# Will this change to a Trainium2 kernel pass its check?

The kernel runs 3 model parts in a row (unet, rnnt, qwen05) on the 8 cores of one Trainium2 chip. It is written with Tile and Bass and kept as a source tree under src/, which a build step joins into one file. The check builds it, runs it in the instruction-level simulator with the race detector on, and compares the outputs with a reference. The source before the change passes.

## The change

~~~diff
--- a/src/common/matmul.py
+++ b/src/common/matmul.py
@@ -6,5 +6,6 @@
             k.stream.open(last)
     return last
 def wide(k, outs, w, x, tiles, width):
-    return [accumulate(k, out, ((x[:, t, :], w[:, t, b * width : (b + 1) * width]) for t in range(tiles))) for b, out in enumerate(outs)]
+    terms = lambda b: ((x[:, t, :], w[:, t, b * width : (b + 1) * width]) for t in range(tiles))
+    return [accumulate(k, out, terms(b)) for b, out in enumerate(outs)]
 
--- a/src/qwen05/layer.py
+++ b/src/qwen05/layer.py
@@ -30,6 +30,7 @@
         during(i, "up a")
         mixed.run(k, b, w, norm.Beside(k, p, b, 2 * i + 1))
         up.run(k, p, a, w, LAST)
+        during(i, "up a, last")
         for t in range(2):
             down.run(k, a, w, t)
         up.run(k, p, b, w, FIRST)
--- a/src/rnnt/layer.py
+++ b/src/rnnt/layer.py
@@ -10,8 +10,9 @@
 def steps(k, p, y, yrows, during):
     first.run(k, p)
     drive.run(k, p, y, yrows)
-    during()
+    during("drive")
     lstm.run(k, p)
+    during("steps")
 def mlp(k, p, halves, during):
     xs, parts = [h.x for h in halves], {}
     for uses in (project.uses(k, p), up.uses(k, p), down.uses(k, p, xs), dict(pe=[p.w_in])):
@@ -21,7 +22,7 @@
         project.emit(k, s, p)
         fill.emit(k, k.arena.banks(6), p.w_in, cf.FILL[0])
         down.emit(k, s, p, xs, up.emit(k, s, p))
-    during()
+    during("mlp")
     fill.run(k, k.arena.pairs[3], p.w_in, cf.FILL[1])
 def send(k, p):
     down.send(k, p)
--- a/src/rnnt/load.py
+++ b/src/rnnt/load.py
@@ -15,8 +15,11 @@
     loads += [whole(t, ins[n][:, :]) for t, n in zip(p.hc, ("h0", "c0"))]
     return [loads]
 def second(k, p):
-    return [matrix(p.w_back, k.group("rnnt_")["w_back"])]
+    ins = k.group("rnnt_")
+    return [matrix(p.w_back, ins["w_back"])]
 def third(k, p):
     ins = k.group("rnnt_")
-    return [matrix(w, ins[n]) for w, n in ((p.w_o, "w_o"), (p.w_up, "w_mup"), (p.w_down, "w_mdown"))]
+    return [matrix(p.w_o, ins["w_o"]), matrix(p.w_up, ins["w_mup"])]
+def fourth(k, p):
+    return [matrix(p.w_down, k.group("rnnt_")["w_mdown"])]
 
--- a/src/rnnt/lstm.py
+++ b/src/rnnt/lstm.py
@@ -7,11 +7,11 @@
     for bank, (m0, m1) in zip(cf.BANKS[i % 2], cf.GROUPS):
         k.nc.tensor.matmul(
             k.arena.banks(bank)[:, 0 : (m1 - m0) * 16], lhsT=k.c.ident32[:], rhs=p.drive[:, i, m0:m1, :].rearrange("p m s -> p (m s)"), start=True, stop=False)
-def recur(k, p, state, bank, m0, m1):
+def recur(k, p, state, bank, m0, m1, gate):
     ps = k.arena.banks(bank)
     for m in range(m0, m1):
         out = ps[:, (m - m0) * 16 : (m - m0) * 16 + 16]
-        mm = matmul.accumulate(k, out, ((p.w_back[:, t, m * 128 : m * 128 + 128], state(t)) for t in range(cf.KT)), start=False, stop=m == m1 - 1)
+        mm = matmul.accumulate(k, out, ((p.w_back[:, t, m * 128 : m * 128 + 128], state(t)) for t in range(cf.KT)), start=False, stop=m == m1 - 1, gate=gate and m == 0)
     return mm
 def run(k, p):
     nc, v, a, pairs = k.nc, k.nc.vector, k.nc.scalar, k.arena.pairs
@@ -24,7 +24,7 @@
             state = (lambda t: p.trail[:, t, i * 16 - 16 : i * 16]) if i else (lambda t: p.state0[:, t * 16 : t * 16 + 16])
             if i:
                 s.pe.wait(s.dve, 4 * i)
-            ready = [s.pe.up(recur(k, p, state, bank, m0, m1)) for bank, (m0, m1) in zip(banks, cf.GROUPS)]
+            ready = [s.pe.up(recur(k, p, state, bank, m0, m1, i == cf.STEPS - 1)) for bank, (m0, m1) in zip(banks, cf.GROUPS)]
             if i < cf.STEPS - 1:
                 preload(k, p, i + 1)
             infor, cand, outg = (k.arena.banks(b) for b in banks)
--- a/src/schedule.py
+++ b/src/schedule.py
@@ -20,29 +20,37 @@
             send(unet_load.second(k, u) + rnnt_load.w_in(k, r, 0, 2))
             qwen_tables.fixed(k, q)
         elif stage == "conv2":
-            send(unet_load.third(k, u) + qwen_load.vectors(k, q) + rnnt_load.w_in(k, r, 2, 3))
+            send(unet_load.third(k, u))
         elif stage == "heads":
-            send(rnnt_load.first(k, r) + rnnt_load.w_in(k, r, 3, 5) + rnnt_load.second(k, r))
+            send(rnnt_load.w_in(k, r, 2, 5) + rnnt_load.second(k, r) + rnnt_load.first(k, r))
+    def in_rnnt(stage):
+        if stage == "drive":
+            send(rnnt_load.third(k, r))
+        elif stage == "steps":
+            send(rnnt_load.fourth(k, r))
+        elif stage == "mlp":
+            send(qwen_load.vectors(k, q) + qwen_load.attention(k, w[0], 0))
     def in_qwen(i, stage):
         if stage == "start":
             qwen_tables.loaded(k, q)
         elif i == 0 and stage == "columns":
             rnnt_layer.send(k, r)
         elif i == 0 and stage == "project a":
-            send(qwen_load.mlp(k, w[1], 1))
+            send(qwen_load.mlp(k, w[0], 0))
         elif i == 0 and stage == "up a":
             k.store(1, r.slots, range(4))
             send(qwen_load.attention(k, w[1], 1))
+        elif i == 0 and stage == "up a, last":
+            send(qwen_load.mlp(k, w[1], 1))
     with tc.manual_schedule(), k.x.open(u.shared + r.shared + q.shared, MOVES):
         send(unet_load.first(k, u))
         k.table("Silu")
         unet_layer.run(k, u, in_unet)
-        send(rnnt_load.third(k, r))
         k.table("Sigmoid")
-        rnnt_layer.steps(k, r, u.y, u.yrows, lambda: send(qwen_load.attention(k, w[0], 0)))
+        rnnt_layer.steps(k, r, u.y, u.yrows, in_rnnt)
         k.table("Exp")
         k.store(0, u.slots, range(6))
-        rnnt_layer.mlp(k, r, q.halves, lambda: send(qwen_load.mlp(k, w[0], 0)))
+        rnnt_layer.mlp(k, r, q.halves, in_rnnt)
         qwen_layer.run(k, q, w, r.sums, in_qwen)
         for h in q.halves:
             k.store(2, h.slots, h.tiles)
~~~

## Review

The diff moves rnnt and qwen weight loads between stages in src/schedule.py. Which lines define send, the stage order, MOVES and the arguments of the open call around the hunk?

~~~text
$ cat -n src/schedule.py | sed -n '1,60p'
1	from src.common.kernel import Kernel
2	from src.qwen05 import layer as qwen_layer
3	from src.qwen05 import load as qwen_load
4	from src.qwen05 import plan as qwen_plan
5	from src.qwen05 import tables as qwen_tables
6	from src.rnnt import layer as rnnt_layer
7	from src.rnnt import load as rnnt_load
8	from src.rnnt import plan as rnnt_plan
9	from src.unet import layer as unet_layer
10	from src.unet import load as unet_load
11	from src.unet import plan as unet_plan
12	MOVES = 49
13	def run(tc, ins, outs):
14	    k = Kernel(tc, ins, outs)
15	    u, r, q = unet_plan.Plan(k), rnnt_plan.Plan(k), qwen_plan.Plan(k)
16	    w = [qwen_plan.Weights(k, i) for i in range(2)]
17	    send = k.stream.send
18	    def in_unet(stage):
19	        if stage == "conv1":
20	            send(unet_load.second(k, u) + rnnt_load.w_in(k, r, 0, 2))
21	            qwen_tables.fixed(k, q)
22	        elif stage == "conv2":
23	            send(unet_load.third(k, u) + qwen_load.vectors(k, q) + rnnt_load.w_in(k, r, 2, 3))
24	        elif stage == "heads":
25	            send(rnnt_load.first(k, r) + rnnt_load.w_in(k, r, 3, 5) + rnnt_load.second(k, r))
26	    def in_qwen(i, stage):
27	        if stage == "start":
28	            qwen_tables.loaded(k, q)
29	        elif i == 0 and stage == "columns":
30	            rnnt_layer.send(k, r)
31	        elif i == 0 and stage == "project a":
32	            send(qwen_load.mlp(k, w[1], 1))
33	        elif i == 0 and stage == "up a":
34	            k.store(1, r.slots, range(4))
35	            send(qwen_load.attention(k, w[1], 1))
36	    with tc.manual_schedule(), k.x.open(u.shared + r.shared + q.shared, MOVES):
37	        send(unet_load.first(k, u))
38	        k.table("Silu")
39	        unet_layer.run(k, u, in_unet)
40	        send(rnnt_load.third(k, r))
41	        k.table("Sigmoid")
42	        rnnt_layer.steps(k, r, u.y, u.yrows, lambda: send(qwen_load.attention(k, w[0], 0)))
43	        k.table("Exp")
44	        k.store(0, u.slots, range(6))
45	        rnnt_layer.mlp(k, r, q.halves, lambda: send(qwen_load.mlp(k, w[0], 0)))
46	        qwen_layer.run(k, q, w, r.sums, in_qwen)
47	        for h in q.halves:
48	            k.store(2, h.slots, h.tiles)
~~~

The lines showed the stages, MOVES = 49 and the open call over u.shared, r.shared and q.shared, and that send is k.stream.send, not its body. What do all lines of src/common/stream.py say on gates, counts and waits?

~~~text
$ grep -rnE . src/common/stream.py
1:from typing import NamedTuple
2:RING = 4
3:class Load(NamedTuple):
4:    tensor: object
5:    out: object
6:    source: object
7:def whole(tensor, source):
8:    return Load(tensor, tensor[:], source)
9:class Stream:
10:    def __init__(self, k):
11:        self.tc, self.queue = k.tc, k.nc.sync
12:        self.ring = [k.tc.alloc_semaphore(f"load{i}") for i in range(RING)]
13:        self.gate, self.opened, self.turn = k.tc.alloc_semaphore("gate"), 0, 0
14:    def open(self, inst):
15:        inst.then_inc(self.gate, 1)
16:        self.opened += 1
17:    def send(self, groups):
18:        done, counts = {}, {}
19:        with self.tc.tile_critical(done=done):
20:            if self.opened:
21:                self.queue.wait_ge(self.gate, self.opened)
22:            for group in groups:
23:                sem = self.ring[self.turn % RING]
24:                self.turn += 1
25:                if counts.get(sem):
26:                    self.queue.wait_ge(sem, counts[sem])
27:                for load in group:
28:                    self.queue.dma_start(out=load.out, in_=load.source).then_inc(sem, 16)
29:                counts[sem] = counts.get(sem, 0) + 16 * len(group)
30:                done[(sem, counts[sem])] = [t[:] for t in {load.tensor.name: load.tensor for load in group}.values()]
~~~

The lines showed send waits on gate for opened, takes ring semaphores by turn modulo 4, and restarts counts at zero in each send. Where in src/ are gate= and stream.open written?

~~~text
$ grep -rnE 'gate|stream|\.opened|during\(|clear|tile_critical|alloc_semaphore|def (place|alloc|tile|open|close)' src
src/main.py:5:def tile_stack_unet_rnnt_qwen05_kernel(tc, ins, outs):
src/qwen05/layer.py:15:    during(0, "start")
src/qwen05/layer.py:19:            during(i, "columns")
src/qwen05/layer.py:21:        during(i, "project a")
src/qwen05/layer.py:30:        during(i, "up a")
src/qwen05/project.py:21:            s.act.wait(s.pe, s.pe.up(matmul.accumulate(k, ps, ((wt[:, t, :], h.ht[:, t, :]) for t in range(cf.KT)), gate=j == 0)))
src/qwen05/plan.py:9:        self.gate, self.up = put(f"q{i}_wg", [128, 7, cf.HID], BF16), put(f"q{i}_wu", [128, 7, cf.HID], BF16)
src/qwen05/up.py:11:    pe, both = [w.gate, w.up, h.ht, *pairs], [*pairs, *p.sg]
src/qwen05/up.py:21:            for b, wt in enumerate((w.gate, w.up)):
src/qwen05/up.py:23:                s.pe.up(matmul.accumulate(k, ps[0:n, b, 0 : cf.HALF], terms, gate=m == b == 0))
src/qwen05/load.py:2:from src.common.stream import Load, whole
src/qwen05/load.py:17:    groups = [[whole(t, ins[n][i].rearrange(TILES, p=128))] for t, n in ((w.gate, "w_gate"), (w.up, "w_up"))]
src/schedule.py:17:    send = k.stream.send
src/common/stream.py:12:        self.ring = [k.tc.alloc_semaphore(f"load{i}") for i in range(RING)]
src/common/stream.py:13:        self.gate, self.opened, self.turn = k.tc.alloc_semaphore("gate"), 0, 0
src/common/stream.py:14:    def open(self, inst):
src/common/stream.py:15:        inst.then_inc(self.gate, 1)
src/common/stream.py:16:        self.opened += 1
src/common/stream.py:19:        with self.tc.tile_critical(done=done):
src/common/stream.py:20:            if self.opened:
src/common/stream.py:21:                self.queue.wait_ge(self.gate, self.opened)
src/common/order.py:4:        self.engine, self.sem, self.n = engine, tc.alloc_semaphore(name), 0
src/common/order.py:28:    with k.tc.tile_critical(done=done):
src/common/matmul.py:1:def accumulate(k, out, terms, start=True, stop=True, gate=False):
src/common/matmul.py:5:        if gate and n == 0:
src/common/matmul.py:6:            k.stream.open(last)
src/common/exchange.py:8:    def open(self, outs, moves):
src/common/attend.py:31:            peaks[n] = s.dve.up(nc.vector.tensor_reduce(out=w[:, 0:1], in_=view, axis=AX.XY, op=ALU.max, negate=True))
src/common/kernel.py:6:from src.common import stream
src/common/kernel.py:13:        self.stream, self.pid = stream.Stream(self), self.nc.sync.partition_id()
src/rnnt/drive.py:14:                mm = matmul.accumulate(k, ps[:, m * 64 : m * 64 + 64], ((p.w_in[:, t, at : at + 128], x[:, t, 0 : cf.ROWS]) for t in range(cf.KT)), gate=m0 == m == 0)
src/rnnt/layer.py:13:    during()
src/rnnt/layer.py:24:    during()
src/rnnt/up.py:13:    k.stream.open(turn.blocks(k, banks(3), tiles[:1], n))
src/rnnt/load.py:1:from src.common.stream import Load, whole
src/unet/layer.py:11:    during("conv1")
src/unet/layer.py:14:    during("conv2")
src/unet/layer.py:18:    during("heads")
src/unet/project.py:29:                    k.stream.open(mm)
src/unet/conv.py:13:                    k.stream.open(mm)
(44 lines in all)
~~~

The same lines of src/common/stream.py pass done to tile_critical and leave open what resets the ring semaphores. Which lines in lib/ define tile_critical and how it treats the done dictionary?

~~~text
$ grep -rnE 'def tile_critical|\bdone\b|def manual_schedule' lib/concourse
(library or docs, not printed)
~~~

Gate openers are in both drive.py and rnnt/up.py, unet/conv.py and unet/project.py, and the qwen project and up steps. The library search pointed to lib/concourse/tile_rust.pyi lines 849 to 854 for tile_critical. Who waits for done, and are its semaphores cleared?

~~~text
$ cat -n lib/concourse/tile_rust.pyi | sed -n '849,905p'
(library or docs, not printed)
~~~

The stub gave the signature and not who waits or what is cleared. The diff loads w_o, w_up, w_down, hc and the qwen vectors and attention weights at new times. Where are these and their neighbours placed in memory?

~~~text
$ grep -rnE 'put\(|def put|put =|place|shared|offset|at=|[^a-z]region|w_down|w_o\b|w_up|state0|\.hc\b' src
src/qwen05/plan.py:5:        put = k.arena.region(f"qwen weights {i}")
src/qwen05/plan.py:7:        self.q, self.k, self.v = (put(f"q{i}_w{n}", [128, 7, 128], BF16) for n in "qkv")
src/qwen05/plan.py:8:        self.o = put(f"q{i}_wo", [128, 7, cf.C], BF16)
src/qwen05/plan.py:9:        self.gate, self.up = put(f"q{i}_wg", [128, 7, cf.HID], BF16), put(f"q{i}_wu", [128, 7, cf.HID], BF16)
src/qwen05/plan.py:10:        self.down = put(f"q{i}_wd", [128, 5, cf.C], BF16)
src/qwen05/plan.py:12:    def __init__(self, put, first, shared, slots, g):
src/qwen05/plan.py:15:        self.x, self.h = put(name("x"), [cf.ROWS, cf.C], F32), put(name("h"), [cf.ROWS, cf.C], BF16)
src/qwen05/plan.py:16:        self.sq, self.norm = put(name("sq"), [cf.ROWS, cf.C], BF16), put(name("norm"), [cf.ROWS, 8], F32)
src/qwen05/plan.py:18:        self.ht = put(name("ht"), [128, 7, cf.HALF], BF16)
src/qwen05/plan.py:19:        self.raw = [put(name(f"raw{i}"), [128, cf.HALF], BF16) for i in range(2)]
src/qwen05/plan.py:20:        self.t1 = [put(name(f"t1{i}"), [128, cf.HALF], BF16) for i in range(2)]
src/qwen05/plan.py:21:        self.t2 = [put(name(f"t2{i}"), [128, cf.HALF], BF16) for i in range(2)]
src/qwen05/plan.py:22:        self.q, self.k = put(name("q"), [128, cf.HALF], BF16), put(name("k"), [128, cf.HALF], BF16)
src/qwen05/plan.py:23:        self.v = put(name("v"), [128, 2, 128], BF16)
src/qwen05/plan.py:24:        self.soft = put(name("soft"), [128, 4, 4], F32)
src/qwen05/plan.py:25:        self.mix = [put(name(f"mix{t}"), [128, 128], BF16) for t in range(2)]
src/qwen05/plan.py:26:        self.mixes, self.mixt = shared(name("mixes"), [cf.ROWS, 8, 128], BF16), put(name("mixt"), [128, 7, cf.ROWS], BF16)
src/qwen05/plan.py:27:        self.hid = put(name("hid"), [128, 5, cf.HALF], BF16)
src/qwen05/plan.py:28:        self.part = [put(name(f"part{t}"), [128, cf.C], BF16) for t in range(2)]
src/qwen05/plan.py:29:        self.parts = [shared(name(f"parts{t}"), [128, cf.C], BF16) for t in range(2)]
src/qwen05/plan.py:31:        self.shared = [*self.hrows, self.mixes, *self.parts, self.slots]
src/qwen05/plan.py:34:        put = k.arena.region("tables")
src/qwen05/plan.py:35:        self.mask, self.perm = put("q_mask", [128, 128], BF16), put("q_perm", [128, 128], BF16)
src/qwen05/plan.py:36:        self.same, self.fold = put("q_same", [128, 16], F32), put("q_fold", [128, 2, cf.ROWS], BF16)
src/qwen05/plan.py:37:        self.cos, self.sin = put("q_cos", [128, cf.T], BF16), put("q_sin", [128, cf.T], BF16)
src/qwen05/plan.py:38:        self.gains = put("q_gains", [cf.ROWS, 4, cf.C], BF16)
src/qwen05/plan.py:39:        self.bv = put("q_bv", [128, 2, 128], BF16)
src/qwen05/plan.py:40:        self.rows, self.cols = put("q_rows", [4, 128], BF16), put("q_cols", [128, 4], F32)
src/qwen05/plan.py:41:        put = k.arena.region("angles")
src/qwen05/plan.py:42:        self.angles = [put(f"q_angle{i}", [128, 4, 32], BF16) for i in range(2)]
src/qwen05/plan.py:43:        self.angles4 = [put(f"q_angle4{i}", [128, 4, 4, 32], BF16) for i in range(2)]
src/qwen05/plan.py:44:        places = [k.arena.region(f"qwen half {g}") for g in range(2)]
src/qwen05/plan.py:45:        put = places[1]
src/qwen05/plan.py:46:        self.p = [put(f"q_p{i}", [128, 512], BF16) for i in range(2)]
src/qwen05/plan.py:47:        self.pt = [put(f"q_pt{i}", [128, 512], BF16) for i in range(2)]
src/qwen05/plan.py:48:        self.sg = [put(f"q_sg{i}", [128, cf.HALF], F32) for i in range(2)]
src/qwen05/plan.py:49:        others = [k.arena.region(f"qwen {name}") for name in ("first", "shared", "slots")]
src/qwen05/plan.py:50:        self.halves = [Half(place, *others, g) for g, place in enumerate(places)]
src/qwen05/plan.py:51:        self.shared = [t for h in self.halves for t in h.shared]
src/qwen05/load.py:13:        out.append(Load(w.o, w.o[64 * j : 64 * j + 64, :, :], ins["w_o"][i, 448 * j : 448 * j + 448, :].rearrange("(r d) c -> d r c", d=64)))
(139 lines in all)
~~~

Qwen tiles come from named arena regions, and the printed part shows no offsets; rnnt placements were cut off. From k.arena.region, which bytes does each region name cover, and what does src/common set as bounds?

~~~text
$ grep -rnE . src/common/arena.py
1:from concourse import mybir
2:F32, BF16 = mybir.dt.float32, mybir.dt.bfloat16
3:BYTES = {F32: 4, BF16: 2}
4:BANK = 512
5:KB = 1024
6:SIZE = 207 * KB + 512
7:REGIONS = {
8:    "consts": (0, 1.75),
9:    "tables": (1.75, 12.5),
10:    "unet weights": (12.5, 27.5),
11:    "rnnt rows": (12.5, 15.25),
12:    "qwen first": (15.25, 22.5),
13:    "rnnt weights": (27.5, 109),
14:    "unet gathers": (54, 62),
15:    "unet convs": (62, 68.5),
16:    "qwen weights 1": (27.5, 70.5),
17:    "qwen half 0": (70.75, 97.75),
18:    "qwen shared": (97.75, 109),
19:    "qwen half 1": (109, 141.5),
20:    "unet work": (109, 145.5),
21:    "rnnt work": (109, 141.5),
22:    "rnnt vectors": (145.5, 151.5),
23:    "rnnt slots": (141.5, 151.75),
24:    "unet slots": (151.75, 161.75),
25:    "qwen weights 0": (162, 205),
26:    "zeros": (162, 164),
27:    "angles": (205, 207.5),
28:    "qwen slots": (162, 190),
29:}
30:class Arena:
31:    def __init__(self, tc):
32:        self.nc = tc.nc
33:        self.slab = self.nc.alloc_sbuf_tensor("arena", [128, SIZE], mybir.dt.uint8)
34:        self.base = self.nc.sbuf_base - SIZE
35:        self.pairs = [self.nc.alloc_psum_tensor(f"banks{i}", [128, 2, BANK], F32) for i in range(4)]
36:    def banks(self, n):
37:        return self.pairs[n // 2][:, n % 2, :]
38:    def region(self, name):
39:        return Region(self, *(int(kb * KB) for kb in REGIONS[name]))
40:class Region:
(49 lines in all)
~~~

Arena lines place qwen weights 0 at 162 to 205 KB and w[1] at 27.5 to 70.5 inside rnnt weights, with most moved loads now later. Open is reuse of ring counts from zero. What do docs say about tile_critical done semaphores, clearing and reuse?

~~~text
$ grep -rnE 'done=|`done`|tile_critical.*(semaphore|clear|reuse|zero)|reset.*semaphore|semaphore.*(reset|cleared|back to (zero|0))' docs
(library or docs, not printed)
~~~

The search pointed to docs/trainium-docs/programming-models/02-tile.md lines 118 to 175; line 147 counts listed values from the section's entry. What does a section with done wait for, and what keeps increments of two sections on one shared semaphore apart?

~~~text
$ cat -n docs/trainium-docs/programming-models/02-tile.md | sed -n '134,176p'
(library or docs, not printed)
~~~

For a section with done=, page 02-tile.md says that listed values count from its entry, that increments of a listed semaphore follow the count of the section before, and that body accesses wait for earlier ones on the same tensors. Unshown is who reads the moved rnnt weights. Which rnnt lines place and use them, hc and w_back?

~~~text
$ grep -rnE 'w_o|w_up|w_down|w_back|\.hc|region\(|put\(|\.run\(|order\.|def uses|fill\.|handshake|k\.x\.' src/rnnt
src/rnnt/drive.py:8:    with order.section(k, pe=[p.w_in, x, *pairs[:2]], dve=[p.drive, p.cols, p.xb, xrows, p.bias, *pairs[:2]]) as s:
src/rnnt/down.py:6:def uses(k, p, xs):
src/rnnt/down.py:8:    return dict(pe=[p.w_down, p.hid, pair], act=[p.sums, p.hn, p.yrows], dve=[pair, p.xb, p.yrows, *xs], pool=[*xs, p.yrows])
src/rnnt/down.py:14:    done = [s.pe.up(mm) for mm in matmul.wide(k, outs, p.w_down, p.hid, cf.UP, cf.HALF)]
src/rnnt/down.py:28:    with order.section(k, dve=[p.yrows, p.yout]) as s:
src/rnnt/down.py:30:    k.x.gather(p.slots[:], p.yout[:], "R t c -> S t R c")
src/rnnt/first.py:7:    with order.section(k, pe=[p.rows, *p.hc, k.c.ident, *pairs[2:]], dve=[p.cols, p.state0, p.cell, *pairs[2:]]) as s:
src/rnnt/first.py:9:        for rows, out, bank in ((p.hc[0], p.state0, 5), (p.hc[1], p.cell, 6)):
src/rnnt/lstm.py:14:        mm = matmul.accumulate(k, out, ((p.w_back[:, t, m * 128 : m * 128 + 128], state(t)) for t in range(cf.KT)), start=False, stop=m == m1 - 1)
src/rnnt/lstm.py:20:    with order.section(k, pe=[p.w_back, p.drive, p.state0, p.trail, k.c.ident32, *pairs], act=act, dve=dve) as s:
src/rnnt/layer.py:11:    first.run(k, p)
src/rnnt/layer.py:12:    drive.run(k, p, y, yrows)
src/rnnt/layer.py:14:    lstm.run(k, p)
src/rnnt/layer.py:20:    with order.section(k, **parts) as s:
src/rnnt/layer.py:22:        fill.emit(k, k.arena.banks(6), p.w_in, cf.FILL[0])
src/rnnt/layer.py:25:    fill.run(k, k.arena.pairs[3], p.w_in, cf.FILL[1])
src/rnnt/project.py:6:def uses(k, p):
src/rnnt/project.py:8:    return dict(pe=[p.w_o, p.trail, pair], act=[], dve=[pair, p.xb, p.stats, p.mv, p.w, p.x1, p.hn], pool=[p.w, k.c.neg_half])
src/rnnt/project.py:12:    done = [s.pe.up(mm) for mm in matmul.wide(k, outs, p.w_o, p.trail, cf.KT, cf.HALF)]
src/rnnt/plan.py:6:        put = k.arena.region("rnnt weights")
src/rnnt/plan.py:7:        self.w_in, self.w_back = put("r_win", [128, 5, 2560], BF16), put("r_wback", [128, 5, 2560], BF16)
src/rnnt/plan.py:8:        self.w_o = put("r_wo", [128, 5, 640], BF16)
src/rnnt/plan.py:9:        self.w_up, self.w_down = put("r_wup", [128, 5, 1280], BF16), put("r_wdown", [128, 10, 640], BF16)
src/rnnt/plan.py:10:        put = k.arena.region("rnnt vectors")
src/rnnt/plan.py:11:        self.rows, self.cols = put("r_rows", [COUNT, 128], BF16), put("r_cols", [128, COUNT], F32)
src/rnnt/plan.py:12:        self.bias = put("r_bias", [64, 2, 640], BF16)
src/rnnt/plan.py:13:        self.hc = [put("r_h0", [16, 640], BF16), put("r_c0", [16, 640], BF16)]
src/rnnt/plan.py:14:        put = k.arena.region("rnnt rows")
src/rnnt/plan.py:15:        self.yrows, self.yout = put("r_yrows", [64, 640], BF16), put("r_yout", [64, 640], BF16)
src/rnnt/plan.py:16:        put = k.arena.region("rnnt work")
src/rnnt/plan.py:17:        self.state0, self.cell = put("r_state0", [128, 80], BF16), put("r_cell", [128, 80], F32)
src/rnnt/plan.py:18:        self.drive = put("r_drive", [128, 4, 20, 16], F32)
src/rnnt/plan.py:19:        self.sig, self.sigo = put("r_sig", [128, 160], F32), put("r_sigo", [128, 80], F32)
src/rnnt/plan.py:20:        self.cand, self.out = put("r_cand", [128, 80], F32), put("r_out", [128, 80], F32)
src/rnnt/plan.py:21:        self.fc, self.ig = put("r_fc", [128, 80], F32), put("r_ig", [128, 80], F32)
src/rnnt/plan.py:22:        self.trail = put("r_trail", [128, 5, 64], BF16)
src/rnnt/plan.py:23:        self.xb, self.x1 = put("r_xb", [64, 2, 320], F32), put("r_x1", [64, 2, 320], F32)
src/rnnt/plan.py:24:        self.stats, self.mv, self.w = put("r_stats", [64, 2, 6], F32), put("r_mv", [64, 2], F32), put("r_w", [64, 4], F32)
src/rnnt/plan.py:25:        self.sums = put("r_sums", [64, 2], F32)
src/rnnt/plan.py:26:        self.hn, self.h = put("r_hn", [64, 640], BF16), put("r_h", [128, 5, 64], BF16)
(48 lines in all)
~~~

Plan lines with the 27.5 KB start show w_down ends inside qwen shared (97.75 to 109), which other cores may fill. From k.x.gather and k.x.open in the diff's neighbourhood, what in exchange.py makes a sender wait for the receiver's earlier work?

~~~text
$ grep -rnE . src/common/exchange.py
1:from contextlib import contextmanager
2:GROUPS = [list(range(8))]
3:RING = 8
4:class Exchange:
5:    def __init__(self, k):
6:        self.k, self.used, self.sent = k, 0, []
7:    @contextmanager
8:    def open(self, outs, moves):
9:        with self.k.tc.collective(replica_groups=GROUPS, shared_outs=[t[:] for t in outs], sems=RING + moves) as self.cc:
10:            yield
11:            for i in range(max(0, len(self.sent) - RING), len(self.sent)):
12:                self.read(i)
13:        assert self.used == moves, self.used
14:    def read(self, i):
15:        self.cc.wait_inc(self.cc.sems[i % RING], self.k.nc.gpsimd.remote_dma_broadcast_local_sem_inc, acquire_for_writing=[self.sent[i]], block_collective=True)
16:    def send(self, dst, src, sem, pattern):
17:        if len(self.sent) >= RING:
18:            self.read(len(self.sent) - RING)
19:        local = self.cc.sems[len(self.sent) % RING]
20:        self.sent.append(src)
21:        return self.cc.remote_dma_broadcast_einops(dst, src, remote_sem=sem, local_sem=local, **pattern)
22:    def gather(self, out, in_, pattern, hold=False):
23:        self.move([(out, in_)], hold, repeat=pattern)
24:    def scatter(self, out, in_, pattern):
25:        self.move([(out, in_)], rearrange=pattern)
26:    def move(self, moves, hold=False, **pattern):
27:        sem = self.cc.sems[RING + self.used]
28:        self.used += 1
29:        count = sum(self.send(dst, src, sem, pattern) for dst, src in moves)
30:        self.cc.wait_inc(sem, count, acquire=[dst for dst, _ in moves], block_collective=hold)
~~~

No handshake per move is written in exchange.py; it opens one collective and sums counts, so the order against w_down stays open. Vectors, attention and w[0].mlp now arrive later. Do any qwen lines read them ahead of their send?

~~~text
$ grep -rnE 'during\(|fill|\.run\(|gather|scatter|w\.(gate|up|down)\b|^def (fixed|loaded|vectors|mlp|attention)|[pq]\.(perm|gains|bv|rows|cols|angles|cos|mask)\b' src/qwen05
src/qwen05/down.py:6:    with order.section(k, pe=[h.hid, w.down, ps], act=[ps, h.part[i]], dve=[ps, h.part[i]]) as s:
src/qwen05/down.py:9:            terms = ((h.hid[0:n, m, i * 128 : i * 128 + 128], w.down[0:n, m, cols]) for m, (_, n) in enumerate(cf.HT))
src/qwen05/down.py:12:    k.x.scatter(h.parts[i][:], h.part[i][:], "R (S s) c -> S (R s) c")
src/qwen05/norm.py:15:        self.act, self.dve, self.pool = [], [h.x, h.norm, p.gains], [h.norm, k.c.neg_half]
src/qwen05/norm.py:28:            done = s.dve.up(v.scalar_tensor_tensor(out=h.h[:], in0=h.x[:], scalar=n[:, 4:5], in1=self.p.gains[:, self.gain, :], op0=ALU.mult, op1=ALU.mult))
src/qwen05/norm.py:40:        k.x.gather(out[:], h.h[16 * i : 16 * i + 16, :], "R s c -> S (R s) c")
src/qwen05/layer.py:14:        norm.run(k, p, h, 0, sums)
src/qwen05/layer.py:15:    during(0, "start")
src/qwen05/layer.py:18:            columns.run(k, a)
src/qwen05/layer.py:19:            during(i, "columns")
src/qwen05/layer.py:20:        project.run(k, p, a, w, turned=True)
src/qwen05/layer.py:21:        during(i, "project a")
src/qwen05/layer.py:23:            fold.run(k, p, b, 2 * i)
src/qwen05/layer.py:24:        heads.run(k, p, a)
src/qwen05/layer.py:25:        project.run(k, p, b, w)
src/qwen05/layer.py:26:        mixed.run(k, a, w)
src/qwen05/layer.py:27:        heads.run(k, p, b, norm.Beside(k, p, a, 2 * i + 1))
src/qwen05/layer.py:29:        up.run(k, p, a, w, FIRST)
src/qwen05/layer.py:30:        during(i, "up a")
src/qwen05/layer.py:31:        mixed.run(k, b, w, norm.Beside(k, p, b, 2 * i + 1))
src/qwen05/layer.py:32:        up.run(k, p, a, w, LAST)
src/qwen05/layer.py:34:            down.run(k, a, w, t)
src/qwen05/layer.py:35:        up.run(k, p, b, w, FIRST)
src/qwen05/layer.py:36:        fold.run(k, p, a, 2 if i == 0 else None)
src/qwen05/layer.py:38:            finish.run(k, a)
src/qwen05/layer.py:39:        up.run(k, p, b, w, LAST)
src/qwen05/layer.py:41:        down.run(k, b, w, 0)
src/qwen05/layer.py:43:            columns.run(k, a)
src/qwen05/layer.py:44:        down.run(k, b, w, 1)
src/qwen05/layer.py:45:    fold.run(k, p, b)
src/qwen05/layer.py:46:    finish.run(k, b)
src/qwen05/tables.py:7:def fixed(k, p):
src/qwen05/tables.py:9:    with order.section(k, pool=[p.mask, p.perm, p.fold, k.c.ident, k.c.ident32, p.same]) as s:
src/qwen05/tables.py:10:        s.pool.up(g.memset(p.mask[:], 0.0))
src/qwen05/tables.py:12:            s.pool.up(g.tensor_copy(p.perm[:, b * 32 : b * 32 + 32], k.c.ident[:, (b ^ 1) * 32 : (b ^ 1) * 32 + 32]))
src/qwen05/tables.py:19:        s.pool.up(g.affine_select(out=p.mask[:], in_=p.mask[:], pattern=[[-1, 128]], compare_op=ALU.is_ge, fill=cf.MASKED, base=0, channel_multiplier=1))
src/qwen05/tables.py:22:def loaded(k, p):
src/qwen05/tables.py:24:    dve = [p.cols, *p.angles, *p.angles4, p.cos, p.sin, *pairs[2:]]
src/qwen05/tables.py:25:    with order.section(k, pe=[p.rows, k.c.ident, *p.angles4, *pairs[2:]], dve=dve) as s:
src/qwen05/tables.py:26:        s.dve.wait(s.dve, columns.to_columns(k, s, p.cols[:], p.rows[:], 7))
(65 lines in all)
~~~

The printed lines show norm.run reading gains at layer.py:14 after the mlp-stage send, tables.loaded after start, and no fill in them; 25 of 65 lines were cut. The remote writes to qwen shared are likely, not fully, closed. Does the changed kernel pass?

## Verdict

1. The change sends part of w_in, w_o, w_up, w_down, the qwen vectors, the loads of w[0] and w[1].mlp later, some of them by several stages, adds one gate opener in lstm.run, and rewrites wide with b bound per call.
2. Late reads: w_o and w_up go out before project and up; w_down goes out after lstm.run and before down.py:14. Vectors precede norm.run (layer.py:14) and tables.loaded; w[0].mlp precedes the up stage. w[1].mlp is sent in layer 0. Closed for the printed readers.
3. Gate: recur opens it once, at m == 0 of the last step. stream.py:21 waits for openings already traced, so the wait needs no later work. The w_down send precedes the mlp section. No cycle is seen.
4. Ring: turn shifts, and counts restart per send. For a semaphore listed in done=, as send lists its ring semaphores, page 02-tile.md says that Tile raises each wait_ge of the body on it by what the semaphore has already counted when the section begins, and that an increment is held back until the count of the section before is complete; stream.py:25-26 waits on reuse inside a send. Closed.
5. Overwrites: w[1] at 27.5 to 70.5 KB covers w_in and part of w_back, whose readers are traced earlier; its loads come no earlier than before the change.
6. The heaviest risk is other cores writing qwen shared (97.75 to 109 KB) over w_down (96.25 to 108.75). PE reads w_down in mlp before this core contributes rows in norm.py:40, and the load finishes before that read. Where hrows lies was not read, so this stays open, likely safe.

Forecast: passes.

## The check

~~~text
tile_stack_unet_rnnt_qwen05.py: 50 modules, 1357 lines
Relative error of output 0 in the simulator: 2.676e-03
Relative error of output 1 in the simulator: 3.648e-03
Relative error of output 2 in the simulator: 4.122e-03
1 passed
~~~

## What the pass rests on

The check passed with output errors between 0.0026 and 0.0042, but a pass does not say why. The choice tried here is the trace place of the w_down send, ahead of the mlp section. Does the check catch down's reads of w_down when that send is traced behind them?

The new fourth load fills w_down in the steps stage, which is traced before rnnt mlp, so Tile can make the matmuls of src/rnnt/down.py line 14 wait for the listed load value. With the same load sent in the mlp stage instead, it is traced behind those matmuls, and Tile has no earlier write of w_down for them to wait on. PE should then read w_down before anything has filled it; no region printed for earlier use covers 96.25 to 108.75 KB except rnnt weights itself.

~~~diff
--- a/src/schedule.py
+++ b/src/schedule.py
@@ -27,9 +27,9 @@
         if stage == "drive":
             send(rnnt_load.third(k, r))
         elif stage == "steps":
-            send(rnnt_load.fourth(k, r))
+            pass
         elif stage == "mlp":
-            send(qwen_load.vectors(k, q) + qwen_load.attention(k, w[0], 0))
+            send(rnnt_load.fourth(k, r) + qwen_load.vectors(k, q) + qwen_load.attention(k, w[0], 0))
     def in_qwen(i, stage):
         if stage == "start":
             qwen_tables.loaded(k, q)
~~~

Likely a bad read: the build should go through, and the simulator should stop on a PE matmul in the rnnt down step that reads uninitialized bytes of r_wdown.

~~~text
tile_stack_unet_rnnt_qwen05.py: 50 modules, 1357 lines
E   concourse.bass_interp.WorkerFailure: Worker process crashed during simulation: 3 (exit code 1), 8 (exit code 1)
E   Worker 3 raised RuntimeError: Attempt to read data for sbuf tensor timed_kernel/r_wdown_170 (id: 72) accessed memory that's uninitialized [len(self.mem_ids) = 187]
E   caused by RuntimeError: in instruction I-1800: OpDebugInfo(OpDebugInfoData { op_name: None, tensorizer_id: None, filename: Some("tile_stack_unet_rnnt_qwen05.py"), lineno: Some(240), bass_funcname: Some("common_matmul__accumulate"), kernel_name: Some("test_tile_stack_unet_rnnt_qwen05:timed_kernel"), 
E   (The other workers' errors are in this exception's `raised`, and on stderr.)
1 failed
~~~

## Why

In src/schedule.py the changed kernel sends rnnt_load.fourth, which fills w_down, at the stage "steps", traced ahead of the mlp section whose matmuls in src/rnnt/down.py line 14 read w_down. With that order the check passed. With the same load sent at the stage "mlp", traced behind those matmuls, they had no earlier load of w_down to wait for, and worker 3 stopped in common_matmul__accumulate on an uninitialized read of r_wdown. This bears out the place of that one send. The runs do not isolate the new gate opening in lstm.run, the ring semaphores, the other moved loads, or the order of remote writes into "qwen shared" against w_down.

Read before the verdict: src/schedule.py:1-60, lib/concourse/tile_rust.pyi:849-905, docs/trainium-docs/programming-models/02-tile.md:134-176.
